# Will this change to a Trainium2 kernel pass its check?

The kernel runs 3 model parts in a row (tinyllama, hgrn, minicpm2) on the 8 cores of one Trainium2 chip. It is written with Tile and Bass and kept as a source tree under src/, which a build step joins into one file. The check builds it, runs it in the instruction-level simulator with the race detector on, and compares the outputs with a reference. The source before the change passes.

## The change

~~~diff
--- a/src/common/arena.py
+++ b/src/common/arena.py
@@ -1,8 +1,8 @@
 import random
 from src.common.timeline import STAGE
 LIMIT = 207 * 1024
-ALIGN = 64
-TRIES = 400
+ALIGN = 32
+TRIES = 2000
 def solve(buffers):
     rows = []
     for name, size, first, last, *slots in buffers:
--- a/src/common/consts.py
+++ b/src/common/consts.py
@@ -6,6 +6,7 @@
     ("ident32", 512, FIRST, LAST),
     ("ones32", 512, FIRST, LAST),
     ("ones", 2, FIRST, LAST),
+    ("warm", 1024, FIRST, LAST),
     ("turn", 256, FIRST, "attn"),
     ("mask", 256, FIRST, "attn"),
     ("landing", 8192, "up2", LAST, 2),
@@ -18,7 +19,7 @@
     ("side", 384, "upA", "proj3", 3),
     ("lift", 384, "upA", "proj3", 2),
     ("sq", 768, "proj", "tail", 2),
-    ("y_own", 1024, "upB", LAST, 2),
+    ("y_own", 1024, "up2", LAST, 2),
 ]
 def _diagonal(nc, t, value, base, columns):
     nc.gpsimd.affine_select(out=t, in_=t, compare_op=ALU.not_equal, fill=value, base=base, pattern=[[-1, columns]], channel_multiplier=1)
@@ -26,6 +27,8 @@
     t = cx.tile(name, [128, 128], dtype)
     cx.nc.gpsimd.memset(t[:], 0.0)
     _diagonal(cx.nc, t[:], 1.0, 0, 128)
+def warm(cx):
+    cx.nc.vector.memset(cx.tile("warm", [128, 512], BF16)[:], 0.0)
 def build(cx):
     nc = cx.nc
     nc.vector.memset(cx.tile("ones32", [128, 128], F32)[:], 1.0)
--- a/src/common/ctx.py
+++ b/src/common/ctx.py
@@ -9,9 +9,10 @@
         self.live, self.turns = {}, {}
         self.pid = self.nc.sync.partition_id()
     def tile(self, name, shape, dtype, chunk=""):
-        offset, step, slots = self.places[name]
-        turn = self.turns.get(name, 0)
-        self.turns[name] = turn + 1
+        place = name + chunk if name + chunk in self.places else name
+        offset, step, slots = self.places[place]
+        turn = self.turns.get(place, 0)
+        self.turns[place] = turn + 1
         size = 2 if dtype == BF16 else 4
         for n in shape[1:]:
             size *= n
--- a/src/common/matmul.py
+++ b/src/common/matmul.py
@@ -1,3 +1,4 @@
+from src.common.ctx import F32
 def accumulate(cx, targets, ktiles, first=True, last=True):
     n, m = len(ktiles), len(targets)
     for i, (k, rhs) in enumerate(ktiles):
@@ -5,4 +6,9 @@
             start, stop = first and i == j == 0, last and i == n - 1 and j == m - 1
             done = cx.nc.tensor.matmul(ps, lhsT=weights(k), rhs=rhs, start=start, stop=stop)
     return done
+def keep_warm(cx, columns, bank):
+    ps = cx.bank([128, 512], F32, (bank,))
+    for at in range(0, columns, 512):
+        n = min(512, columns - at)
+        cx.nc.tensor.matmul(ps[:, :n], lhsT=cx["ident"][:], rhs=cx["warm"][:, :n], start=True, stop=True)
 
--- a/src/common/stream.py
+++ b/src/common/stream.py
@@ -6,7 +6,7 @@
         self.name, self.first, self.last, self.pieces = name, first, last, pieces
     def buffers(self):
         out = []
-        for i, (shape, _) in enumerate(self.pieces):
+        for i, (shape, *_) in enumerate(self.pieces):
             size = 2
             for n in shape[1:]:
                 size *= n
@@ -21,15 +21,17 @@
     def feed(self, *names, count=None):
         for name in names:
             todo = self.loads[name].pieces[len(self.arrived[name]) :]
-            for shape, fill in todo[:count]:
-                self._start(name, shape, fill)
+            for shape, fill, *prepare in todo[:count]:
+                self._start(name, shape, fill, *prepare)
     def hold(self, instruction):
         self.gate = instruction
-    def _start(self, name, shape, fill):
+    def _start(self, name, shape, fill, prepare=None):
         cx, semaphore = self.cx, self.ring[self.turn % RING]
         self.turn += 1
         tile = cx.tile(f"{name}.{len(self.arrived[name])}", shape, BF16)
         parts = fill(cx.ins, tile)
+        if prepare is not None:
+            prepare(cx.nc, tile)
         with cx.tc.tile_critical(name="load", done={(semaphore, 16 * len(parts)): [tile]}):
             section = cx.tc.active_crit_inst
             for dst, src in parts:
--- a/src/hgrn/gates.py
+++ b/src/hgrn/gates.py
@@ -12,7 +12,7 @@
     scale = norm.gathered_row(cx, cx["sums_ally0g" + chunk.name][:OWNERS], chunk.groups, D, "row3", (7,), chunk.name)
     for (name, at), bank in zip(COLUMNS.items(), banks):
         ps[name] = cx.bank([128, n], F32, (bank,))
-        matmul.accumulate(cx, [(ps[name][:], lambda k: cx.stream.ktile("wg2", k)[:, at : at + 128])], ktiles)
+        last = matmul.accumulate(cx, [(ps[name][:], lambda k: cx.stream.ktile("wg2", k)[:, at : at + 128])], ktiles)
         if name == "f0":
             next(scale)
         if name == "f1u1":
@@ -20,7 +20,7 @@
             row = cx["row3" + chunk.name]
             keeps.append(_keep_and_feed(cx, 0, ps["f0"][:], ps["u0"][:], row))
             keeps.append(_keep_and_feed(cx, 1, ps[name][0:64], ps[name][64:128], row))
-        yield
+        yield last
     sides = [cx.tile("side2", [rows, n], BF16) for rows in (128, 64)]
     glu.silu_scaled(cx, ps["y0"][:], row[:], sides[0][:])
     glu.silu_scaled(cx, ps["y1"][64:128], row[64:128], sides[1][:])
--- a/src/hgrn/plan.py
+++ b/src/hgrn/plan.py
@@ -24,7 +24,7 @@
     Load("wg2", "upA", "gatesB", by_ktiles(KT, 640, 4, lambda ins: [(0, ins["hgrn_w_f"]), (256, ins["hgrn_w_u"]), (448, ins["hgrn_w_y"])])),
     Load("wp2", "upA", "proj2B", rows_192("hgrn_w_o_own")),
     Load("wgu2", "gatesA", "proj3", by_ktiles(KT, 1024, 3, lambda ins: [(0, ins["hgrn_w_mgate"]), (512, ins["hgrn_w_mup"])])),
-    Load("wd2", "gatesA", "proj3", by_ktiles(4, 1536, 2, lambda ins: [(0, ins["hgrn_w_mdown"])])),
+    Load("wd2", "upA", "proj3", by_ktiles(4, 1536, 2, lambda ins: [(0, ins["hgrn_w_mdown"])])),
 ]
 def join_ends(cx):
     for t in cx.stream.arrived["wg2"]:
--- a/src/hgrn/project.py
+++ b/src/hgrn/project.py
@@ -8,9 +8,9 @@
     for m in range(2):
         nc.tensor.matmul(ps[:, m], lhsT=cx["bias_o"][:, m * 128 : m * 128 + 128], rhs=cx["ones_row"][:, :n], start=False, stop=False)
     targets = [(ps[:, m], lambda k, m=m: cx.stream.ktile("wp2", k)[:, m * 128 : m * 128 + 128]) for m in range(2)]
-    matmul.accumulate(cx, targets, ktiles(cx["z_full" + chunk.name], cx["z_half" + chunk.name]), first=False)
+    last = matmul.accumulate(cx, targets, ktiles(cx["z_full" + chunk.name], cx["z_half" + chunk.name]), first=False)
     send(cx, chunk, ps, "hgrn_g_m", "xg2", "xn2")
-    yield
+    yield last
     residual.send_sums(cx, chunk, "xg2")
     yield
 def ktiles(full, half):
--- a/src/minicpm2/plan.py
+++ b/src/minicpm2/plan.py
@@ -4,10 +4,10 @@
 from src.minicpm2.config import BLOCKS, KT, PAIRS, SEQS
 BUFFERS = [
     ("kT3", PAIRS * 642 * 2, "mid", "scores"),
-    ("h3", KT * 24 * 2, "qkv3", "qkv3"), ("flat3", 1280, "qkv3", "qkv3"), ("angles3", 128, "in", "qkv3"),
-    ("rot3", 1024, "qkv3", "qkv3", 3), ("turned3", 512, "qkv3", "qkv3"), ("new_v", 128, "in", "mix"),
-    ("qz", 1880, "in", "scores"), ("own3", 48, "in", "mix"), ("spread3", 48, "mix", "mix"),
-    ("p3", 1284, "scores", "mix"), ("pT3", 720, "mix", "mix"), ("p_new", 144, "in", "mix"),
+    ("h3", KT * 24 * 2, "qkv3", "qkv3"), ("flat3", 1280, "qkv3", "qkv3"), ("angles3", 128, "up2", "qkv3"),
+    ("rot3", 1024, "qkv3", "qkv3", 3), ("turned3", 512, "qkv3", "qkv3"), ("new_v", 128, "up2", "mix"),
+    ("qz", 1880, "up2", "scores"), ("own3", 48, "up2", "mix"), ("spread3", 48, "mix", "mix"),
+    ("p3", 1284, "scores", "mix"), ("pT3", 720, "mix", "mix"), ("p_new", 144, "up2", "mix"),
     ("m4", 768, "mix", "mix"), ("mA", 48, "mix", "fin3"), ("mB", 48, "mix", "fin3"),
     ("m_full", 384, "tail", "proj3"), ("m_half", 432, "tail", "proj3"),
     ("xn3", 192, "proj3", "proj3"), ("sq3", 96, "proj3", "proj3"), ("x4", 100, "proj3", "fin3"), ("x4_all", 832, "qkv3", "fin3"),
@@ -27,11 +27,11 @@
     return [(t[:], ins["minicpm2_w_down"].rearrange("(k p) n -> p k n", p=120))]
 LOADS = [
     Load("k_past", "upA", "proj2B", _past("minicpm2_k_past")),
-    Load("wq3", "tail", "qkv3", by_ktiles(KT, 320, 12, lambda ins: [(at, ins["minicpm2_w_" + x]) for at, x in ((0, "q"), (192, "k"), (256, "v"))])),
-    Load("v_past", "tail", "mix", _past("minicpm2_v_past")),
-    Load("wp3", "qkv3", "proj3", rows_192("minicpm2_w_o_own")),
+    Load("wq3", "up2", "qkv3", by_ktiles(KT, 320, 12, lambda ins: [(at, ins["minicpm2_w_" + x]) for at, x in ((0, "q"), (192, "k"), (256, "v"))])),
+    Load("v_past", "gatesB", "mix", _past("minicpm2_v_past")),
+    Load("wp3", "upA", "proj3", rows_192("minicpm2_w_o_own")),
     Load("wgu3", "qkv3", "up3", by_ktiles(KT, 960, 3, lambda ins: [(0, ins["minicpm2_w_gate"]), (480, ins["minicpm2_w_up"])])),
-    Load("wd3", "qkv3", "up3", [([120, 4, 1536], _down)]),
+    Load("wd3", "mix", "up3", [([120, 4, 1536], _down)]),
 ]
 EXCHANGES = {
     "m": ("m", "T", [("m_full", "", [128, 8, SEQS], BF16), ("m_half", "", [128, 9, SEQS], BF16)]),
--- a/src/schedule.py
+++ b/src/schedule.py
@@ -1,5 +1,5 @@
 from concourse import bass, mybir
-from src.common import arena, consts, vectors
+from src.common import arena, consts, matmul, vectors
 from src.common.chunks import A, B, BODY, TAIL
 from src.common.ctx import BF16, F32, Ctx
 from src.common.exchange import Exchange
@@ -27,11 +27,11 @@
         cx.stream = Stream(cx, LOADS)
         with tc.manual_schedule(engines=ORDERED):
             start(cx)
-            tinyllama(cx)
-            hgrn(cx)
+            hgrn(cx, tinyllama(cx))
             minicpm2(cx)
             cx.exchange.finish()
 def start(cx):
+    consts.warm(cx)
     consts.identity(cx, "ident", BF16)
     consts.identity(cx, "ident32", F32)
     inputs.load(cx)
@@ -48,9 +48,7 @@
     go(project1.run(cx, A, 0), project1.run(cx, B, 1))
     up, scale = mlp1.up_by_rows(cx, A), mlp1.row(cx, A)
     cx.stream.hold(some(up, 1))
-    cx.stream.feed("wd1", "wg2", "wp2", "k_past")
-    p1.pad_down(cx)
-    qkv3.prepare(cx)
+    cx.stream.feed("wd1", "wg2", "wp2", "k_past", "wd2", "wp3")
     some(up, 6)
     some(scale, 1)
     some(up, 3)
@@ -59,21 +57,24 @@
     scale, down = mlp1.row(cx, B), mlp1.down(cx, A, ANY)
     some(scale, 1)
     go(up)
-    some(down, 1)
+    up = mlp1.up(cx, B, early=True)
+    some(up, 1)
     go(scale, down)
-def hgrn(cx):
-    up, summed = mlp1.up(cx, B), finish1.reduce(cx, A, 6)
+    return up
+def hgrn(cx, up):
+    summed = finish1.reduce(cx, A, 6)
     some(up, 3)
     some(summed, 1)
     some(up, 1)
     go(summed)
     go(up)
-    cx.stream.feed("wgu2", "wd2")
+    cx.stream.feed("wgu2", count=3)
     p2.join_ends(cx)
     go(gates.run(cx, A, (0, 1, 2, 3, 4)), scan.run(cx, A))
     down, projected = mlp1.down(cx, B, ANY), project2.run(cx, A, 6)
     some(down, 6)
-    some(projected, 1)
+    cx.stream.hold(some(projected, 1))
+    cx.stream.feed("wgu2")
     some(down, 1)
     go(projected, down)
     turning = cache.turn(cx, lambda: cx.spare)
@@ -82,21 +83,24 @@
     summed, up, scale = finish1.reduce(cx, B, 6), mlp2.up(cx, A, A, (0, 1, 4, 5), early=True), mlp2.row(cx, A)
     some(summed, 1)
     some(scale, 1)
-    cx.stream.hold(some(up, 1))
+    some(up, 1)
     go(summed, scale)
     some(up, 1)
-    go(gates.run(cx, B, (0, 1, 2, 3, 4)))
-    go(scan.run(cx, B))
+    gated = gates.run(cx, B, (0, 1, 2, 3, 4))
+    cx.stream.hold(some(gated, 1))
+    cx.stream.feed("v_past")
+    go(gated, scan.run(cx, B))
     consts.landings(cx)
+    qkv3.prepare(cx)
     go(up, mlp2.down(cx, A, ANY))
     projected = project2.run(cx, B, 6)
-    some(projected, 1)
+    cx.stream.hold(some(projected, 1))
+    cx.stream.feed("wq3")
     cx.spare = (2, 3)
     some(turning, 3)
     go(projected, turning)
     tail, scale = mlp2.up(cx, TAIL, B, ANY, early=True), mlp2.row(cx, B)
-    cx.stream.hold(some(tail, 1))
-    cx.stream.feed("wq3", "v_past")
+    some(tail, 1)
     go(scale, finish1.store(cx, A, 6), tail, mlp2.down(cx, TAIL, ANY), finish1.store(cx, B, 5))
 def minicpm2(cx):
     body = (unit for stage in (mlp2.up(cx, BODY, B, (0, 1, 2)), mlp2.down(cx, BODY, (0, 1, 2))) for unit in stage)
@@ -106,16 +110,21 @@
     some(body, 1)
     asking = qkv3.run(cx)
     cx.stream.hold(some(asking, 1))
-    cx.stream.feed("wp3", "wgu3", "wd3")
+    cx.stream.feed("wgu3")
     some(body, 1)
     go(asking)
-    for step, units in ((scores.run(cx), (1, 0)), (mix.run(cx), (0, 0))):
-        for count in units:
-            some(step, 1)
-            some(body, count)
-        go(step)
+    scored = scores.run(cx)
+    some(scored, 1)
+    some(body, 1)
+    go(scored)
+    cx.stream.feed("wd3")
+    go(mix.run(cx))
     go(body, finish2.store(cx, A, 2))
     go(project3.run(cx))
-    go(finish2.reduce(cx, BODY, B, 2), finish2.store(cx, B, 0))
-    go(mlp3.up(cx), mlp3.down(cx), finish3.run(cx))
+    matmul.keep_warm(cx, 8192, 3)
+    go(finish2.reduce(cx, BODY, B, 2))
+    matmul.keep_warm(cx, 6144, 3)
+    up = mlp3.up(cx)
+    some(up, 1)
+    go(finish2.store(cx, B, 0), up, mlp3.down(cx), finish3.run(cx))
 
--- a/src/tinyllama/attention.py
+++ b/src/tinyllama/attention.py
@@ -1,4 +1,4 @@
-from src.common import softmax, transpose
+from src.common import matmul, softmax, transpose
 from src.common.ctx import BF16, F32
 from src.common.exchange import ROWS
 from src.tinyllama import qkv
@@ -14,6 +14,7 @@
             if n == 0:
                 qkv.tile(cx, 0)
             p[n] = _weights(cx, t, head)
+            matmul.keep_warm(cx, 512 if t < 2 else 256, 7)
             if head == 1 and t + 1 < TT:
                 qkv.tile(cx, t + 1)
         if 0 <= n - LAG_NORM < len(items):
--- a/src/tinyllama/mlp.py
+++ b/src/tinyllama/mlp.py
@@ -32,7 +32,7 @@
         yield last
     for i in range(6):
         _gated(cx, i, banks[i], cx["row2" + chunk.name], hid)
-def up(cx, chunk):
+def up(cx, chunk, early=False):
     x, n = cx["xg1_all" + chunk.name], chunk.n
     hid = _hidden(cx, chunk)
     ktiles = [(k, x[:, k // 2, (k % 2) * n : (k % 2) * n + n]) for k in range(KT)]
@@ -40,6 +40,8 @@
         ps = cx.bank([128, 2, n], F32, (6, 0, 1, 2, 3, 4, 5))
         for side, at in _tiles(i):
             matmul.accumulate(cx, [(ps[:, side], lambda k, at=at: cx.stream.ktile(W, k)[:, at : at + 128])], ktiles)
+        if early and i == 0:
+            yield
         _gated(cx, i, ps, cx["row2" + chunk.name], hid)
         yield
 def down(cx, chunk, ring):
--- a/src/tinyllama/plan.py
+++ b/src/tinyllama/plan.py
@@ -10,8 +10,8 @@
     ("qT", 1536, "qkv", "attn"), ("kT", 768, "qkv", "attn"), ("v", 384, "qkv", "attn"),
     ("p", 768, "attn", "attn", 5), ("pT", 768, "attn", "attn", 6),
     ("mixT", 768, "attn", "upA", 2), ("mix_all", 6144, "in", "proj", 2),
-    ("xn1", 1536, "proj", "mid", 2), ("xg1", 768, "proj", "upB", 2), ("xg1_all", 6144, "attn", "upB", 2),
-    ("row2", 768, "upA", "upB", 2), ("hid1", 2304, "upA", "downB", 2),
+    ("xn1", 1536, "proj", "mid", 2), ("xg1", 768, "proj", "upB", 2), ("xg1_allA", 6144, "attn", "upA"), ("xg1_allB", 6144, "attn", "upB"),
+    ("row2", 768, "upA", "upB", 2), ("hid1A", 2304, "upA", "upB"), ("hid1B", 2304, "upA", "downB"),
     ("part1", 6144, "upA", "gatesB"), ("recv1", 6144, "proj", "mid"),
     ("y0", 768, "upB", "tail", 2), ("y0g", 768, "upB", "up2", 2), ("y0g_all", 6144, "upA", "gatesB"),
 ]
@@ -25,19 +25,19 @@
     return [(t[:, i], ins["tinyllama_w_" + x].rearrange("(p kt) n -> p kt n", kt=KT)) for i, x in enumerate("kv")]
 def _down_last(ins, t):
     return [(t[0:64, 0], ins["tinyllama_w_down"][640:704])]
+def _pad(nc, t):
+    nc.vector.memset(t[64:128, 0], 0.0)
 _down = by_ktiles(5, 2048, 2, lambda ins: [(0, ins["tinyllama_w_down"][0:640])])
 LOADS = [
     Load("wkv_raw", "in", "qkv", [([128, 2, KT, 64], _kv_piece)]),
     Load("wq", "in", "qkv", [([128, 4, 256], _p_major("tinyllama_w_q", 4)(k)) for k in range(0, KT, 4)]),
     Load("wo1", "in", "proj", by_ktiles(KT, 256, 8, lambda ins: [(0, ins["tinyllama_w_o"])])),
     Load("wgu1", "in", "upB", by_ktiles(KT, 2 * HIDDEN + 64, 2, lambda ins: [(0, ins["tinyllama_w_gate"]), (HIDDEN + 64, ins["tinyllama_w_up"])])),
-    Load("wd1", "attn", "downB", _down + [([128, 1, 2048], _down_last)]),
+    Load("wd1", "upA", "downB", _down + [([128, 1, 2048], _down_last, _pad)]),
 ]
 def join_ends(cx, piece):
     t = cx.stream.arrived["wgu1"][piece]
     cx.nc.scalar.copy(t[:, :, HIDDEN : HIDDEN + 64], t[:, :, 2 * HIDDEN :])
-def pad_down(cx):
-    cx.nc.vector.memset(cx.stream.arrived["wd1"][3][64:128, 0], 0.0)
 def _half(c):
     every = [128, 8, 2 * c.n]
     return {
--- a/src/tinyllama/project.py
+++ b/src/tinyllama/project.py
@@ -10,9 +10,9 @@
             nc.tensor.matmul(ps[:, m, t * 128 + lo - chunk.lo : t * 128 + hi - chunk.lo], lhsT=own[:, t, m * 128 : m * 128 + 128], rhs=cx["ident"][:, lo:hi], start=first, stop=False)
             first = False
     targets = [(ps[:, m], lambda k, m=m: cx.stream.ktile("wo1", k)[:, m * 128 : m * 128 + 128]) for m in range(2)]
-    matmul.accumulate(cx, targets, [(k, mix[:, k // 2, (k % 2) * n : (k % 2) * n + n]) for k in range(KT)], first=False)
+    last = matmul.accumulate(cx, targets, [(k, mix[:, k // 2, (k % 2) * n : (k % 2) * n + n]) for k in range(KT)], first=False)
     send(cx, chunk, ps, "tinyllama_g_m", "xg1", "xn1")
-    yield
+    yield last
     residual.send_sums(cx, chunk, "xg1")
     yield
 def _token_tiles(chunk):
--- a/src/tinyllama/qkv.py
+++ b/src/tinyllama/qkv.py
@@ -1,4 +1,4 @@
-from src.common import norm, transpose
+from src.common import matmul, norm, transpose
 from src.common.ctx import ALU, BF16, F32
 from src.tinyllama import inputs
 from src.tinyllama.config import D, KT, TT
@@ -8,12 +8,14 @@
     inputs.join_kv(cx)
     for t in range(TT):
         inputs.turn(cx, t)
-    inputs.spread(cx)
     banks = [cx.bank([128, 384], F32, (b,)) for b in BANKS]
     weights = [lambda k: cx["wkv"][:, k, :], *(lambda k, m=m: cx.stream.ktile("wq", k)[:, m * 128 : m * 128 + 128] for m in range(2))]
     for k in range(KT):
+        if k == 4:
+            inputs.spread(cx)
         for ps, w in zip(banks, weights):
             nc.tensor.matmul(ps[:], lhsT=w(k), rhs=cx["h1"][:, k, :], start=k == 0, stop=k == KT - 1)
+    matmul.keep_warm(cx, 4096, 0)
     kv, q0, q1 = banks
     raw_kv, raw_q = cx.tile("raw_kv", [128, 384], BF16), cx.tile("raw_q", [128, 2, 384], BF16)
     _tables(cx)
~~~

## Review

The change edits the arena, the stream, several plans and the order of the schedule. The schedule fixes the emission order. In which order does the unchanged source feed loads, hold gates and run stages?

~~~text
$ cat -n src/schedule.py | sed -n '1,80p'
1	from concourse import bass, mybir
2	from src.common import arena, consts, vectors
3	from src.common.chunks import A, B, BODY, TAIL
4	from src.common.ctx import BF16, F32, Ctx
5	from src.common.exchange import Exchange
6	from src.common.stream import Stream
7	from src.common.weave import run as go, some
8	from src.tinyllama import plan as p1, inputs, qkv as qkv1, attention, project as project1, mlp as mlp1, finish as finish1
9	from src.hgrn import plan as p2, gates, scan, project as project2, mlp as mlp2, finish as finish2
10	from src.minicpm2 import plan as p3, cache, qkv as qkv3, scores, mix, project as project3, mlp as mlp3, finish as finish3
11	LOADS = p1.LOADS + p2.LOADS + p3.LOADS
12	BUFFERS = consts.BUFFERS + p1.BUFFERS + p2.BUFFERS + p3.BUFFERS + [b for load in LOADS for b in load.buffers()]
13	EXCHANGES = p1.EXCHANGES | p2.EXCHANGES | p3.EXCHANGES
14	ORDER = (
15	    "mixA", "mixB", "xg1A", "xg1B", "part1A", "y0gA", "zA", "xg2A", "part1B", "y0gB", "zB", "part2A", "xg2B",
16	    "y0A", "part2T", "y0B", "x3", "m", "part2D", "y1A", "x4", "y1B", "y2",
17	)
18	ORDERED = {getattr(mybir.EngineType, e) for e in ("PE", "Activation", "DVE", "Pool", "SP")}
19	ANY = tuple(range(7))
20	def run(tc, ins, outs):
21	    places = arena.solve(BUFFERS)
22	    with tc.tile_pool(name="arena", bufs=1) as sbuf, tc.psum_pool(name="banks", bufs=1) as psum:
23	        cx = Ctx(tc, dict(ins), outs, sbuf, psum, places)
24	        owned = bass.ds((cx.pid % 6) * 256, 256)
25	        for name in ("hgrn_w_o", "minicpm2_w_o"):
26	            cx.ins[name + "_own"] = cx.ins[name][:, owned]
27	        cx.stream = Stream(cx, LOADS)
28	        with tc.manual_schedule(engines=ORDERED):
29	            start(cx)
30	            tinyllama(cx)
31	            hgrn(cx)
32	            minicpm2(cx)
33	            cx.exchange.finish()
34	def start(cx):
35	    consts.identity(cx, "ident", BF16)
36	    consts.identity(cx, "ident32", F32)
37	    inputs.load(cx)
38	    inputs.load_small(cx)
39	    vectors.load(cx)
40	    cx.stream.feed("wo1", "wgu1")
41	    cx.exchange = Exchange(cx, [EXCHANGES[name] for name in ORDER])
42	def tinyllama(cx):
43	    qkv1.run(cx)
44	    consts.build(cx)
45	    vectors.turn(cx)
46	    gates.prepare(cx)
47	    attention.run(cx, {1: lambda: attention.send(cx, A), 2: lambda: attention.send(cx, B)})
48	    go(project1.run(cx, A, 0), project1.run(cx, B, 1))
49	    up, scale = mlp1.up_by_rows(cx, A), mlp1.row(cx, A)
50	    cx.stream.hold(some(up, 1))
51	    cx.stream.feed("wd1", "wg2", "wp2", "k_past")
52	    p1.pad_down(cx)
53	    qkv3.prepare(cx)
54	    some(up, 6)
55	    some(scale, 1)
56	    some(up, 3)
57	    go(scale)
58	    some(up, 4)
59	    scale, down = mlp1.row(cx, B), mlp1.down(cx, A, ANY)
60	    some(scale, 1)
61	    go(up)
62	    some(down, 1)
63	    go(scale, down)
64	def hgrn(cx):
65	    up, summed = mlp1.up(cx, B), finish1.reduce(cx, A, 6)
66	    some(up, 3)
67	    some(summed, 1)
68	    some(up, 1)
69	    go(summed)
70	    go(up)
71	    cx.stream.feed("wgu2", "wd2")
72	    p2.join_ends(cx)
73	    go(gates.run(cx, A, (0, 1, 2, 3, 4)), scan.run(cx, A))
74	    down, projected = mlp1.down(cx, B, ANY), project2.run(cx, A, 6)
75	    some(down, 6)
76	    some(projected, 1)
77	    some(down, 1)
78	    go(projected, down)
79	    turning = cache.turn(cx, lambda: cx.spare)
80	    cx.spare = (2, 3)
~~~

Lines 34 to 80 give the order of start, of tinyllama and of the first part of hgrn. How do ctx.py lines 1 to 27 turn a place into an address, count turns and pick a PSUM bank?

~~~text
$ cat -n src/common/ctx.py | sed -n '1,27p'
1	from concourse import mybir
2	BF16, F32, I32 = mybir.dt.bfloat16, mybir.dt.float32, mybir.dt.int32
3	ALU, ACT = mybir.AluOpType, mybir.ActivationFunctionType
4	BANK = 2048
5	class Ctx:
6	    def __init__(self, tc, ins, outs, sbuf, psum, places):
7	        self.tc, self.nc, self.ins, self.outs = tc, tc.nc, ins, outs
8	        self.sbuf, self.psum, self.places = sbuf, psum, places
9	        self.live, self.turns = {}, {}
10	        self.pid = self.nc.sync.partition_id()
11	    def tile(self, name, shape, dtype, chunk=""):
12	        offset, step, slots = self.places[name]
13	        turn = self.turns.get(name, 0)
14	        self.turns[name] = turn + 1
15	        size = 2 if dtype == BF16 else 4
16	        for n in shape[1:]:
17	            size *= n
18	        assert size <= step, f"{name}: {size} bytes in a buffer of {step}"
19	        t = self.sbuf.tile(list(shape), dtype, offset=offset + (turn % slots) * step, name=f"{name}{turn}")
20	        self.live[name + chunk] = t
21	        return t
22	    def __getitem__(self, name):
23	        return self.live[name]
24	    def bank(self, shape, dtype, ring):
25	        turn = self.turns.get(ring, 0)
26	        self.turns[ring] = turn + 1
27	        return self.psum.tile(list(shape), dtype, offset=ring[turn % len(ring)] * BANK, name=f"bank{ring[turn % len(ring)]}")
~~~

ctx.tile will now prefer name plus chunk. Hazards so far: stage ranges shorter than real use, warm banks, memset before load. The attention file receives the bank 7 warm-up. Which tiles, banks and emission order stand in src/tinyllama/attention.py lines 1 to 57?

~~~text
$ cat -n src/tinyllama/attention.py | sed -n '1,57p'
1	from src.common import softmax, transpose
2	from src.common.ctx import BF16, F32
3	from src.common.exchange import ROWS
4	from src.tinyllama import qkv
5	from src.tinyllama.config import HEADS, TT
6	LAG_NORM, LAG_FLIP, LAG_MIX = 1, 2, 4
7	def run(cx, after):
8	    items = [(t, head) for t in range(TT) for head in range(HEADS)]
9	    cx.live["mix_banks"] = [None] * (HEADS // 2)
10	    p, pT = {}, {}
11	    for n in range(len(items) + LAG_MIX):
12	        if n < len(items):
13	            t, head = items[n]
14	            if n == 0:
15	                qkv.tile(cx, 0)
16	            p[n] = _weights(cx, t, head)
17	            if head == 1 and t + 1 < TT:
18	                qkv.tile(cx, t + 1)
19	        if 0 <= n - LAG_NORM < len(items):
20	            weights, total = p[n - LAG_NORM]
21	            softmax.normalise(cx, weights, total)
22	        if 0 <= n - LAG_FLIP < len(items):
23	            pT[n - LAG_FLIP] = _flip(cx, p.pop(n - LAG_FLIP)[0], *items[n - LAG_FLIP])
24	        if 0 <= n - LAG_MIX:
25	            t, head = items[n - LAG_MIX]
26	            _mix(cx, pT.pop(n - LAG_MIX), t, head)
27	            if head == HEADS - 1 and t in after:
28	                after[t]()
29	def _weights(cx, t, head):
30	    nc, at, keys = cx.nc, (head % 2) * 64, (t + 1) * 128
31	    ps = cx.bank([128, keys], F32, (0, 1, 6))
32	    q, k = cx["qT"][at : at + 64, head // 2, t * 128 : keys], cx["kT"][at : at + 64, :keys]
33	    nc.tensor.matmul(ps[:], lhsT=q, rhs=k, start=True, stop=False)
34	    nc.tensor.matmul(ps[:, t * 128 :], lhsT=cx["ident"][:], rhs=cx["mask"][:], start=False, stop=True)
35	    p = cx.tile("p", [128, keys], BF16)
36	    return p[:], softmax.exponents(cx, ps[:], p[:])
37	def _flip(cx, p, t, head):
38	    nc = cx.nc
39	    ps = cx.bank([128, t + 1, 128], BF16, (2, 3))
40	    for j in range(t + 1):
41	        transpose.to_bank(cx, ps[:, j, :], [(0, p[:, j * 128 : j * 128 + 128])])
42	    pT = cx.tile("pT", [128, t + 1, 128], BF16)
43	    nc.scalar.copy(pT[:], ps[:])
44	    return pT
45	def _mix(cx, pT, t, head):
46	    if t == 0 and head % 2 == 0:
47	        cx["mix_banks"][head // 2] = cx.bank([128, 384], F32, (4 + head // 2,))
48	    at = (head % 2) * 64
49	    out = cx["mix_banks"][head // 2][at : at + 64, t * 128 : t * 128 + 128]
50	    for j in range(t + 1):
51	        cx.nc.tensor.matmul(out, lhsT=cx["v"][:, j, :], rhs=pT[:, j, :], start=j == 0, stop=j == t)
52	def send(cx, chunk):
53	    nc = cx.nc
54	    mixT = cx.tile("mixT", [128, 2, chunk.n], BF16)
55	    for pair, bank in enumerate(cx["mix_banks"]):
56	        (nc.vector.tensor_copy if pair else nc.scalar.copy)(mixT[:, pair, :], bank[:, chunk.lo : chunk.lo + chunk.n])
57	    cx.exchange.send("mix" + chunk.name, [(cx["mix_all" + chunk.name][:], mixT[:].rearrange("p m t -> p (m t)"), ROWS)])
~~~

The mlp of tinyllama gains early and split hid1 and xg1_all buffers. How do up_by_rows, row, up and down in src/tinyllama/mlp.py name and read their tiles?

~~~text
$ cat -n src/tinyllama/mlp.py | sed -n '1,57p'
1	from src.common import glu, matmul, norm
2	from src.common.ctx import ALU, BF16, F32
3	from src.tinyllama.config import D, KT
4	from src.tinyllama.plan import join_ends
5	W = "wgu1"
6	def _tiles(i):
7	    return [(0, 640)] if i == 5 else [(0, i * 128), (1, 768 + i * 128)]
8	def row(cx, chunk):
9	    return norm.gathered_row(cx, cx["sums_allxg1" + chunk.name][:], chunk.groups, D, "row2", (7,), chunk.name)
10	def _hidden(cx, chunk):
11	    hid = cx.tile("hid1", [128, 6, chunk.n], BF16, chunk.name)
12	    cx.nc.gpsimd.memset(hid[64:128, 5, :], 0.0)
13	    return hid
14	def _gated(cx, i, ps, row, hid):
15	    if i == 5:
16	        glu.gated_split(cx, ps[:, 0], row[:], hid[0:64, 5, :])
17	    else:
18	        glu.gated_pair(cx, ps[:], row[:], hid[:, i, :])
19	def up_by_rows(cx, chunk):
20	    x, n = cx["xg1_all" + chunk.name], chunk.n
21	    hid = _hidden(cx, chunk)
22	    banks = [cx.bank([128, 2, n], F32, (i,)) for i in range(6)]
23	    for k in range(KT):
24	        if k % 2 == 0:
25	            join_ends(cx, k // 2)
26	        rhs = x[:, k // 2, (k % 2) * n : (k % 2) * n + n]
27	        for i in range(6):
28	            tiles = _tiles(i)
29	            for side, at in tiles:
30	                start, stop = k == 0 and side == 0, k == KT - 1 and side == tiles[-1][0]
31	                last = cx.nc.tensor.matmul(banks[i][:, side], lhsT=cx.stream.ktile(W, k)[:, at : at + 128], rhs=rhs, start=start, stop=stop)
32	        yield last
33	    for i in range(6):
34	        _gated(cx, i, banks[i], cx["row2" + chunk.name], hid)
35	def up(cx, chunk):
36	    x, n = cx["xg1_all" + chunk.name], chunk.n
37	    hid = _hidden(cx, chunk)
38	    ktiles = [(k, x[:, k // 2, (k % 2) * n : (k % 2) * n + n]) for k in range(KT)]
39	    for i in range(6):
40	        ps = cx.bank([128, 2, n], F32, (6, 0, 1, 2, 3, 4, 5))
41	        for side, at in _tiles(i):
42	            matmul.accumulate(cx, [(ps[:, side], lambda k, at=at: cx.stream.ktile(W, k)[:, at : at + 128])], ktiles)
43	        _gated(cx, i, ps, cx["row2" + chunk.name], hid)
44	        yield
45	def down(cx, chunk, ring):
46	    nc, hid, n = cx.nc, cx["hid1" + chunk.name], chunk.n
47	    part = cx.tile("part1", [128, 8, 2, n], BF16)
48	    for s in range(8):
49	        ps = cx.bank([128, 2, n], F32, ring)
50	        for m in range(2):
51	            at = s * 256 + m * 128
52	            for k in range(6):
53	                nc.tensor.matmul(ps[:, m], lhsT=cx.stream.ktile("wd1", k)[:, at : at + 128], rhs=hid[:, k, :], start=k == 0, stop=k == 5)
54	        (nc.scalar.copy if s % 2 else nc.vector.tensor_copy)(part[:, s], ps[:])
55	        yield
56	    recv = cx["recv1" + chunk.name]
57	    cx.exchange.send("part1" + chunk.name, [(recv[:], part[:].rearrange("p s m t -> p s (m t)"), "R p S f -> S p R f")], form="rearrange")
~~~

mlp.py lines 39 to 44 take ring 6, 0 to 5, so the added early yield leaves the first tile unread, while down at line 49 rings through ANY. Ring ANY has its own turn in ctx.bank lines 25 to 27, so the number of tiles already taken from it decides which banks the eight units of down A take. attention.py lines 31, 39 and 47 leave bank 7 unused. How do run and some in weave.py advance the units?

~~~text
$ cat -n src/common/weave.py | sed -n '1,9p'
1	def run(*stages):
2	    for stage in stages:
3	        for _ in stage:
4	            pass
5	def some(stage, units):
6	    out = None
7	    for _ in range(units):
8	        out = next(stage, None)
9	    return out
~~~

In weave.py lines 1 to 9 some advances by units and run drains stages in turn, so down A emits eight PSUM tiles, and with the turn of ANY at 0 its s of 6 takes bank 6 while the first tile of up B is unread. The outcome of a tile placed over a still unread tile depends on the library. What do the docs say on releases of overlapping tiles?

~~~text
$ grep -rnE 'overlap|release|manual_schedule|offset=' docs
(library or docs, not printed)
~~~

The grep in docs pointed to 02-tile.md lines 48 to 61, which treat tiles placed by offset. What do those lines say of a tile read after a later tile took its bytes?

~~~text
$ cat -n docs/trainium-docs/programming-models/02-tile.md | sed -n '40,110p'
(library or docs, not printed)
~~~

Page 02-tile.md, lines 48 to 62, says that the first write of an offset tile waits for the last use of earlier tiles there. Which engines read the PSUM tile in gated_pair of glu.py, and so stand behind the copies of down?

~~~text
$ cat -n src/common/glu.py | sed -n '1,19p'
1	from src.common.ctx import ACT, ALU, BF16, F32
2	def silu_scaled(cx, ps, scale, out):
3	    nc, (rows, n) = cx.nc, ps.shape
4	    pre = cx.tile("pre", [128, n], F32)
5	    nc.vector.tensor_tensor(out=pre[:rows], in0=ps, in1=scale, op=ALU.mult)
6	    nc.scalar.activation(out=out, in_=pre[:rows], func=ACT.Silu)
7	def gated_pair(cx, ps, scale, out):
8	    nc, n = cx.nc, ps.shape[2]
9	    pre, side = cx.tile("pre", [128, 2, n], F32), cx.tile("side", [128, n], BF16)
10	    nc.vector.tensor_tensor(out=pre[:], in0=ps, in1=scale.unsqueeze(1).to_broadcast([128, 2, n]), op=ALU.mult)
11	    nc.scalar.activation(out=side[:], in_=pre[:, 0], func=ACT.Silu)
12	    nc.vector.tensor_tensor(out=out, in0=side[:], in1=pre[:, 1], op=ALU.mult)
13	def gated_split(cx, ps, scale, out):
14	    nc, n = cx.nc, ps.shape[1]
15	    pre, lift, side = cx.tile("pre", [64, n], F32), cx.tile("lift", [64, n], BF16), cx.tile("side", [64, n], BF16)
16	    nc.vector.tensor_tensor(out=pre[:], in0=ps[0:64], in1=scale[0:64], op=ALU.mult)
17	    nc.scalar.activation(out=side[:], in_=pre[:], func=ACT.Silu)
18	    nc.vector.tensor_tensor(out=lift[:], in0=ps[64:128], in1=scale[64:128], op=ALU.mult)
19	    nc.vector.tensor_tensor(out=out, in0=side[:], in1=lift[:], op=ALU.mult)
~~~

glu.py line 10 reads the tile on nc.vector. The change also adds a warm-up on bank 0 before the q and kv banks are read in src/tinyllama/qkv.py. Which banks does BANKS name, and which tiles do lines 1 to 48 read after the matmuls?

~~~text
$ cat -n src/tinyllama/qkv.py | sed -n '1,48p'
1	from src.common import norm, transpose
2	from src.common.ctx import ALU, BF16, F32
3	from src.tinyllama import inputs
4	from src.tinyllama.config import D, KT, TT
5	BANKS = (4, 5, 6)
6	def run(cx):
7	    nc = cx.nc
8	    inputs.join_kv(cx)
9	    for t in range(TT):
10	        inputs.turn(cx, t)
11	    inputs.spread(cx)
12	    banks = [cx.bank([128, 384], F32, (b,)) for b in BANKS]
13	    weights = [lambda k: cx["wkv"][:, k, :], *(lambda k, m=m: cx.stream.ktile("wq", k)[:, m * 128 : m * 128 + 128] for m in range(2))]
14	    for k in range(KT):
15	        for ps, w in zip(banks, weights):
16	            nc.tensor.matmul(ps[:], lhsT=w(k), rhs=cx["h1"][:, k, :], start=k == 0, stop=k == KT - 1)
17	    kv, q0, q1 = banks
18	    raw_kv, raw_q = cx.tile("raw_kv", [128, 384], BF16), cx.tile("raw_q", [128, 2, 384], BF16)
19	    _tables(cx)
20	    nc.scalar.mul(raw_kv[0:64], kv[0:64], 0.125)
21	    nc.vector.tensor_copy(raw_q[:, 0, :], q0[:])
22	    nc.scalar.copy(raw_q[:, 1, :], q1[:])
23	    nc.vector.tensor_copy(raw_kv[64:128], kv[64:128])
24	    cx.tile("qT", [128, 2, 384], BF16), cx.tile("kT", [128, 384], BF16), cx.tile("v", [128, TT, 64], BF16)
25	def _tables(cx):
26	    scale = cx.live["scale1"] = norm.scale_columns(cx, cx["sums1"][:], D)
27	    row = norm.row_broadcast(cx, scale, "row1", (7,))
28	    cx.live["tables"] = [cx.tile("turned", [128, 384], F32) for _ in range(2)]
29	    for ps, out in zip(cx["angle_banks"], cx["tables"]):
30	        cx.nc.vector.tensor_tensor(out=out[:], in0=ps[:], in1=row[:], op=ALU.mult)
31	def tile(cx, t):
32	    nc, tokens = cx.nc, slice(t * 128, t * 128 + 128)
33	    kv, q, qT, kT = cx["raw_kv"], cx["raw_q"], cx["qT"], cx["kT"]
34	    _rotate(cx, kv[0:64, tokens].unsqueeze(1), tokens, kT[0:64, tokens].unsqueeze(1))
35	    nc.scalar.copy(kT[64:128, tokens], kT[0:64, tokens])
36	    _rotate(cx, q[:, :, tokens], tokens, qT[:, :, tokens])
37	    ps = cx.bank([128, 64], BF16, (7,))
38	    transpose.to_bank(cx, ps, [(0, kv[64:128, tokens])])
39	    nc.vector.tensor_scalar(out=cx["v"][:, t, :], in0=ps[:], scalar1=cx["scale1"][:, t : t + 1], scalar2=None, op0=ALU.mult)
40	def _rotate(cx, raw, tokens, out):
41	    nc, (n, m, width) = cx.nc, raw.shape
42	    cos, sin = (x[:n, tokens].unsqueeze(1).to_broadcast([n, m, width]) for x in cx["tables"])
43	    swapped = cx.bank([128, m, width], F32, (7,))
44	    nc.tensor.matmul(swapped[:n], lhsT=cx["turn"][:n, :n], rhs=raw, start=True, stop=True)
45	    straight, crossed = cx.tile("rot", [128, m, width], F32), cx.tile("rot", [128, m, width], F32)
46	    nc.gpsimd.tensor_tensor(out=straight[:n], in0=raw, in1=cos, op=ALU.mult)
47	    nc.vector.tensor_tensor(out=crossed[:n], in0=swapped[:n], in1=sin, op=ALU.mult)
48	    nc.vector.tensor_tensor(out=out, in0=straight[:n], in1=crossed[:n], op=ALU.add)
~~~

BANKS is 4, 5, 6. By line 48 of 02-tile.md the first write of an offset tile waits for the last use of tiles written earlier on its bytes, and the schedule is manual. Which lines of 02-tile.md describe whether the manual order is the traced order for each engine, and what an impossible order does?

~~~text
$ grep -rnE 'manual_schedule|Manual schedule|Deadlock|traced order' docs/trainium-docs/programming-models/02-tile.md
(library or docs, not printed)
~~~

02-tile.md line 206 asks for a written order that can run, and names one case where the compile ends in a deadlock: a pool slot is needed that nothing but a later instruction of the same engine frees. Trace-time faults would come first: does exchange.py pass the chunk for xg1_all when it makes tiles?

~~~text
$ cat -n src/common/exchange.py | sed -n '1,71p'
1	from concourse import mybir
2	from concourse.replica_groups import get_cc_xor_peer_info
3	from src.common.ctx import F32
4	GROUPS = [list(range(8))]
5	ARMS = 256
6	RING = 48
7	LOOSE = 2
8	ROWS = "R p f -> S p R f"
9	TO_RANK0 = "rank0"
10	class Exchange:
11	    def __init__(self, cx, order):
12	        self.cx, self.order, self.at, self.unread = cx, order, -1, {}
13	        self._open_next()
14	    def _open_next(self):
15	        self.at += 1
16	        if self.at == len(self.order):
17	            return
18	        cx, (name, stream, tiles) = self.cx, self.order[self.at]
19	        self._settle(stream)
20	        if stream == TO_RANK0:
21	            cx["landings"].reverse()
22	            landing = [cx["landings"][0][:]]
23	        else:
24	            landing = [cx.tile(buffer, shape, dtype, chunk)[:] for buffer, chunk, shape, dtype in tiles]
25	        slots = RING if self.at == 0 else 4 if len(tiles) > 1 else 2
26	        self.opening = cx.tc.collective(replica_groups=GROUPS, shared_outs=landing, sems=slots, stream=stream, alternate_barrier_sems=stream == TO_RANK0)
27	        self.cc = self.opening.__enter__()
28	        self.free = list(self.cc.sems)
29	    def _close(self):
30	        self.opening.__exit__(None, None, None)
31	        self._open_next()
32	    def _settle(self, stream):
33	        old = list(self.unread)[:-LOOSE] if len(self.unread) > LOOSE else []
34	        for key in [*old, *(k for k in self.unread if k[0] == stream)]:
35	            if key in self.unread:
36	                cc, slot, count, sources = self.unread.pop(key)
37	                cc.wait_inc(slot, count, acquire_for_writing=sources, block_collective=True)
38	    def finish(self):
39	        for key in list(self.unread):
40	            self._settle(key[0])
41	    def send(self, name, parts, form="repeat", last=True):
42	        assert self.order[self.at][0] == name, (self.order[self.at], name)
43	        cc, arrived, read = self.cc, self.free.pop(), self.free.pop()
44	        total = 0
45	        for dst, src, pattern in parts:
46	            total += cc.remote_dma_broadcast_einops(dst, src, remote_sem=arrived, local_sem=read, **{form: pattern})
47	        cc.wait_inc(arrived, total, acquire=[dst for dst, _, _ in parts])
48	        count = len(parts) * self.cx.nc.gpsimd.remote_dma_broadcast_local_sem_inc
49	        self.unread[self.order[self.at][1], name, last] = (cc, read, count, [src for _, src, _ in parts])
50	        if last:
51	            self._close()
52	    def send_192(self, name, full, half, sent_full, sent_half):
53	        self.send(name, [(full, sent_full, ROWS), (half[0:64, 1:9], sent_half, ROWS), (half[64:128, 0:8], sent_half, ROWS)])
54	    def send_words(self, name, dst, src):
55	        self.send(name, [(dst[:].bitcast(F32), src[:].bitcast(F32), ROWS)])
56	    def send_to_rank0(self, name, shape, src):
57	        assert self.order[self.at][0] == name, (self.order[self.at], name)
58	        cx, cc = self.cx, self.cc
59	        rows, width = shape
60	        dst = cx["landings"][0][:rows, : 8 * width].rearrange("p (r f) -> p r f", r=8)
61	        for arm in cx.tc.SwitchCoreId([mybir.EngineType.Pool], n=ARMS):
62	            rank = arm.logical % 8
63	            peer = _route(arm, rank, 0)
64	            cc.remote_dma(dst[:, rank], src, remote_sem=cc.sems[0], pid=peer.peer_pid, routing_id=peer.peer_routing_id, dma_engine_mask=peer.peer_dma_mask)
65	            if rank == 0:
66	                engines = sum(bin(_route(arm, r, 0).peer_dma_mask).count("1") for r in range(8))
67	                cc.wait_inc(cc.sems[0], engines, acquire=[dst])
68	        self._close()
69	        return dst
70	def _route(arm, sender, receiver):
71	    return get_cc_xor_peer_info(arm.logical - arm.logical % 8 + sender, sender ^ receiver, node_id_4=arm.node_id_4)
~~~

exchange.py line 24 passes the chunk, so xg1_allA and xg1_allB resolve; by 02-tile.md line 184 the engines listed for a manual schedule keep their written order inside its region. The bank 6 collision of up B and down A weighs most. Does the check stop there?

## Verdict

1. The change draws the first unit of mlp1.up(cx, B, early=True) before go(scale, down). That unit takes bank 6, the first of the ring in tinyllama/mlp.py line 40, and yields before _gated.
2. Down A then runs to its end. Lines 48 and 49 allocate eight tiles from the seven banks of ANY (schedule.py line 19), so whatever the ring's turn is, some tile takes bank 6. With the turn at 0 it is s of 6.
3. Before the change, up B began after down A was drained (schedule.py lines 63 and 65), and _gated followed its matmuls at once.
4. By line 48 of 02-tile.md, a tile placed by offset is first written only after earlier tiles that share its bytes have been used for the last time. That use is the nc.vector read in glu.py line 10, written later, in hgrn. DVE and PE are ordered (schedule.py line 18). For s of 6, mlp.py line 54 copies on vector before that read; the copy waits for the PE matmul, which waits for the read. This closes a cycle.
5. Closed: attention leaves bank 7 free of long-lived tiles (lines 31, 39, 47), BANKS is 4, 5, 6, and xg1_all and hid1 pass a chunk.
6. Open: the arena's fit was not summed; the memset before the wd1 load, the bank 3 warm-up and the stage ranges were not proven. They weigh less than the cycle.

Forecast: deadlock.

## The check

~~~text
tile_stack_tinyllama_hgrn_minicpm2.py: 41 modules, 1376 lines
E   concourse.bass_interp.DeadlockException: Deadlock detected!
E   Tile wgu2.00_1615 (needed by I-5156, InstRemoteWaitInc from src/common/stream.py:35) is waiting for a slot of tag 'offset=74816 bytes=6144 bufs=1 align_bytes=32' of pool 'arena' (bufs=1); live tiles on the bytes of that tag's free slots: hid10_885, wgu1.30_197.
E   Tile bank6_1367 (needed by I-1368, InstMatmult from src/tinyllama/mlp.py:55) is waiting for a slot of tag 'offset=12288 bytes=2048 bufs=1 align_bytes=32' of pool 'banks' (bufs=1); all of that tag's slots are held by bank6_1244.
E   If the tiles on a line above must be live at the same time, raise bufs= for their tag or give some of them another tag.
E   If tiles on the same bytes must be live at the same time, give one of them other bytes, for example with offset= or a larger ring window.
Core 0 deadlocked waiting for tile slot wgu2.00_1615 (space=SB, bytes=786432, tag=Some("offset=74816 bytes=6144 bufs=1 align_bytes=32_arena_95")) in I-5156
Core 0 deadlocked waiting for tile slot bank6_1367 (space=PSUM, bytes=262144, tag=Some("offset=12288 bytes=2048 bufs=1 align_bytes=32_banks_98")) in I-1368
(cores stuck: [0]; every core's waits and its program are in check.log)
1 failed
~~~

## Finding the cause

The check shows that bank6_1367, needed by the matmul at mlp.py line 55, waits for a slot held by bank6_1244, and that wgu2.0 waits for hid1 and wgu1. A shorter ring for down A would shift the turn of ANY. How do src/hgrn/mlp.py lines 1 to 32 use their rings, notably the early unit?

~~~text
$ cat -n src/hgrn/mlp.py | sed -n '1,32p'
1	from src.common import glu, matmul, norm
2	from src.common.chunks import within
3	from src.common.ctx import BF16, F32
4	from src.hgrn.config import D, KT, OWNERS
5	def row(cx, whole):
6	    return norm.gathered_row(cx, cx["sums_allxg2" + whole.name][:OWNERS], whole.groups, D, "row4", (7,), whole.name)
7	def up(cx, part, whole, ring, early=False):
8	    x = cx["xg2_all" + whole.name]
9	    tokens = within(part, whole)
10	    hid = cx.tile("hid2", [128, 4, part.n], BF16, part.name)
11	    ktiles = [(k, x[:, k // 2, (k % 2) * whole.n + tokens.start : (k % 2) * whole.n + tokens.stop]) for k in range(KT)]
12	    for i in range(4):
13	        ps = cx.bank([128, 2, part.n], F32, ring)
14	        for side, at in enumerate((i * 128, 512 + i * 128)):
15	            last = matmul.accumulate(cx, [(ps[:, side], lambda k, at=at: cx.stream.ktile("wgu2", k)[:, at : at + 128])], ktiles)
16	        if early and i == 0:
17	            yield last
18	        glu.gated_pair(cx, ps[:], cx["row4" + whole.name][:, tokens], hid[:, i, :])
19	        yield
20	def down(cx, part, ring):
21	    nc, hid, n = cx.nc, cx["hid2" + part.name], part.n
22	    out = cx.tile("part2", [128, 8, 2, n], BF16)
23	    nc.gpsimd.memset(out[:, OWNERS:], 0.0)
24	    for s in range(OWNERS):
25	        ps = cx.bank([128, 2, n], F32, ring)
26	        for m in range(2):
27	            at = s * 256 + m * 128
28	            matmul.accumulate(cx, [(ps[:, m], lambda k, at=at: cx.stream.ktile("wd2", k)[:, at : at + 128])], [(k, hid[:, k, :]) for k in range(4)])
29	        (nc.scalar.copy if s % 2 else nc.vector.tensor_copy)(out[:, s], ps[:])
30	        yield
31	    recv = cx["recv2" + part.name]
32	    cx.exchange.send("part2" + part.name, [(recv[:], out[:].rearrange("p s m t -> p s (m t)"), "R p S f -> S p R f")], form="rearrange")
~~~

hgrn/mlp.py line 13 takes each bank from the ring passed in; with early, the first unit yields at line 17, before gated_pair at line 18. project2.run for A takes bank 6 between units of down B in hgrn. Where does src/hgrn/project.py read its bank, before or after its first yield?

~~~text
$ grep -rnE . src/hgrn/project.py
1:from src.common import matmul, residual
2:from src.common.ctx import F32
3:from src.tinyllama.project import send
4:def run(cx, chunk, bank):
5:    nc, y, n = cx.nc, cx["y0" + chunk.name], chunk.n
6:    ps = cx.bank([128, 2, n], F32, (bank,))
7:    nc.tensor.matmul(ps[:], lhsT=cx["ident"][:], rhs=y[:], start=True, stop=False)
8:    for m in range(2):
9:        nc.tensor.matmul(ps[:, m], lhsT=cx["bias_o"][:, m * 128 : m * 128 + 128], rhs=cx["ones_row"][:, :n], start=False, stop=False)
10:    targets = [(ps[:, m], lambda k, m=m: cx.stream.ktile("wp2", k)[:, m * 128 : m * 128 + 128]) for m in range(2)]
11:    last = matmul.accumulate(cx, targets, ktiles(cx["z_full" + chunk.name], cx["z_half" + chunk.name]), first=False)
12:    send(cx, chunk, ps, "hgrn_g_m", "xg2", "xn2")
13:    yield last
14:    residual.send_sums(cx, chunk, "xg2")
15:    yield
16:def ktiles(full, half):
17:    return [(k, full[:, k, :]) for k in range(8)] + [(8 + j, half[:, 2 * j + 1, :]) for j in range(4)]
~~~

hgrn/project.py line 12 hands the bank to send before the first yield at line 13. Which lines of src/schedule.py now name ANY or down?

~~~text
$ grep -rnE 'ANY|down|mlp1\.up' src/schedule.py
19:ANY = tuple(range(7))
49:    up, scale = mlp1.up_by_rows(cx, A), mlp1.row(cx, A)
57:    scale, down = mlp1.row(cx, B), mlp1.down(cx, A, ANY)
60:    up = mlp1.up(cx, B, early=True)
62:    go(scale, down)
74:    down, projected = mlp1.down(cx, B, ANY), project2.run(cx, A, 6)
75:    some(down, 6)
78:    some(down, 1)
79:    go(projected, down)
95:    go(up, mlp2.down(cx, A, ANY))
102:    tail, scale = mlp2.up(cx, TAIL, B, ANY, early=True), mlp2.row(cx, B)
104:    go(scale, finish1.store(cx, A, 6), tail, mlp2.down(cx, TAIL, ANY), finish1.store(cx, B, 5))
106:    body = (unit for stage in (mlp2.up(cx, BODY, B, (0, 1, 2)), mlp2.down(cx, BODY, (0, 1, 2))) for unit in stage)
129:    go(finish2.store(cx, B, 0), up, mlp3.down(cx), finish3.run(cx))
~~~

Line 57 hands the ring ANY to down A. Tile bank6_1244 is the holder that the message names. Which lines of check.log mention it, and does one show which instruction frees it?

~~~text
$ grep -rnE bank6_1244 check.log
27978:E   Tile bank6_1367 (needed by I-1368, InstMatmult from src/tinyllama/mlp.py:55) is waiting for a slot of tag 'offset=12288 bytes=2048 bufs=1 align_bytes=32' of pool 'banks' (bufs=1); all of that tag's slots are held by bank6_1244.
~~~

check.log names bank6_1244 once, as holder; schedule.py line 57 is where ANY reaches down A; hgrn/project.py reads bank 6 in send before its first yield, and the early tail unit takes one bank. Does a ring without bank 6 for down A let the build finish?

The message names bank6_1367, wanted by the down matmul at tinyllama/mlp.py line 55 and waiting for a slot held by bank6_1244. The change draws the first unit of up B at schedule.py lines 60 and 61, which takes bank 6, the head of its ring, and stops before _gated. Line 62 then drains down A, whose eight units pass through ANY, bank 6 included. The copy of that unit is written ahead of the read of bank6_1244 in _gated, so PE and DVE wait for each other. The early yield that line 60 asks for set it off, together with the unchanged ring at line 57. The wait of wgu2.0 for hid1 and wgu1 likely follows from it, since down A and up B read those tiles.

~~~diff
--- a/src/schedule.py
+++ b/src/schedule.py
@@ -54,7 +54,7 @@
     some(up, 3)
     go(scale)
     some(up, 4)
-    scale, down = mlp1.row(cx, B), mlp1.down(cx, A, ANY)
+    scale, down = mlp1.row(cx, B), mlp1.down(cx, A, (0, 1, 2, 3, 4, 5))
     some(scale, 1)
     go(up)
     up = mlp1.up(cx, B, early=True)
~~~

The build likely gets past both waits and the check passes: down A then cycles through banks 0 to 5, bank 6 stays with up B until _gated reads it, and the shifted turn of ANY gives the early tail unit bank 0, from the 14 earlier units. A second fault hidden by this one remains possible.

~~~text
tile_stack_tinyllama_hgrn_minicpm2.py: 41 modules, 1376 lines
Relative error of output 0 in the simulator: 4.647e-03
Relative error of output 1 in the simulator: 6.338e-03
Relative error of output 2 in the simulator: 6.594e-03
1 passed
~~~

## Why

In the changed src/schedule.py, the first unit of mlp1.up for B writes its matmuls into bank 6 and yields before _gated reads it; go(scale, down) then emits all eight units of mlp1.down for A, whose ring ANY includes bank 6. The down unit on bank 6 has its copy on DVE written ahead of the DVE read in gated_pair (src/common/glu.py), and that copy needs a matmul waiting for the same read. Tile's scheduler stopped the build: bank6_1367 waited for a slot held by bank6_1244. Giving down A banks 0 to 5 made the check pass; the reported wait of wgu2.0 also disappeared, with no separate edit. In these runs, a pause between a tile's matmuls and their read failed where a whole stage written inside it reused the bank, and held where the work inside took other banks.

Read before the verdict: src/schedule.py:1-80, src/common/ctx.py:1-27, src/tinyllama/attention.py:1-57, src/tinyllama/mlp.py:1-57, src/common/weave.py:1-9, docs/trainium-docs/programming-models/02-tile.md:40-110, src/common/glu.py:1-19, src/tinyllama/qkv.py:1-48, src/common/exchange.py:1-71.
